# Will this change to a Trainium2 kernel pass its check?

The kernel runs 3 model parts in a row (pythia1b, helium, granmoe) on the 8 cores of one Trainium2 chip. It is written with Tile and Bass and kept as a source tree under src/, which a build step joins into one file. The check builds it, runs it in the instruction-level simulator with the race detector on, and compares the outputs with a reference. The source before the change passes.

## The change

~~~diff
--- a/src/granmoe/body.py
+++ b/src/granmoe/body.py
@@ -7,15 +7,14 @@
 from src.pythia1b import finish as p_finish
 from src.pythia1b import second
 FILL = 2
-def decode(k, lane_1, meanwhile):
+def decode(k, lane_1):
     k.act.preload_act_table_set("natural_log_exp_and_others")
     late, lane_0 = second.down_late(k, (0, 1, 2, 3)), h_finish.fold_on_dve(k, 0)
     values = prepare.sort_values(k)
     squared = project.inputs(k, 6)
     take(lane_1)
     h_body.send_lane(k, 1)
-    meanwhile(k)
-    project.root(k, 7, squared)
+    project.root(k, 4, squared)
     projected = project.products(k, 5)
     take(late, FILL)
     project.keep(k, 5, projected)
@@ -27,13 +26,13 @@
     take(values)
     take(lane_0)
     folded = h_finish.fold(k, 1, 0)
-    attend.sums(k, (6, 7), powers)
+    attend.sums(k, (6, 5), powers)
     halves = [(slice(96 * n, 96 * n + 96), k.a[f"rows_h{n}"][:, :OWN]) for n in range(2)]
     k.pieces_h = to_rows(k, k.a["own_h"], halves, 2, ("act", "dve"), folded, k.folded_h)
-    mixed = attend.mix(k, 5)
+    mixed = attend.mix(k, 1)
     k.part_z = attend.output(k, 4, mixed)
     finish.residual(k, 6)
 def late_rows(k):
-    p_finish.open_late(k, (5, 7))
-    k.pieces_late = p_finish.rows_late(k, (5, 7))
+    p_finish.open_late(k, (5, 0))
+    k.pieces_late = p_finish.rows_late(k, (5, 0))
 
--- a/src/helium/body.py
+++ b/src/helium/body.py
@@ -1,10 +1,12 @@
 from src.common import exchange
 from src.common.exchange import arrival, sent
 from src.common.fold import to_rows
-from src.common.shapes import EARLY
+from src.common.shapes import EARLY, OWN
 from src.helium import down, gate_up, norm
 from src.pythia1b import finish
 DOWN_BANKS = (0, 1, 2, 3)
+EARLY_BANK = 7
+LAST_BANK = 7
 def squares(k, lane):
     norm.squares(k, lane, sent(k, "part_b0"), sent(k, "part_b1"))
 def inputs(k):
@@ -15,7 +17,9 @@
 def gate_and_up(k):
     k.joined, k.gated = [None] * 7, [None] * 7
     k.act.preload_act_table_set("natural_log_exp_and_others")
+    opened = finish.residual(k, "early", EARLY_BANK)
     filled = gate_up.together(k, (0, 1, 2))
+    folded_early = finish.fold_early(k, EARLY_BANK, opened)
     norm.root(k, 1)
     k.act.preload_act_table_set("silu_and_others")
     gate_up.scale(k, 0, filled)
@@ -23,19 +27,21 @@
     for f in range(4):
         gate_up.join(k, f)
         gate_up.scale(k, f + 2, filled if f == 0 else gate_up.single(k, f + 2))
+        if f == 1:
+            early_rows(k, folded_early)
     gate_up.join(k, 4)
     gate_up.join(k, 5)
     gate_up.scale(k, 6, gate_up.single(k, 6))
     gate_up.join(k, 6)
     k.gate_up_done = k.now("pe")
+def early_rows(k, folded):
+    (k.piece_early,) = to_rows(k, k.a["own_early"], [(slice(0, EARLY), k.a["rows_early"][:, :OWN])], EARLY_BANK, ("act",), folded)
 def down_first(k):
     for d in range(3):
         down.product(k, d, DOWN_BANKS[d], range(6))
-    opened = finish.residual(k, "early", 4)
     for d in range(8):
-        bank = DOWN_BANKS[d % 4]
+        bank = LAST_BANK if d == 7 else DOWN_BANKS[d % 4]
         down.keep_part(k, d, bank, down.product(k, d, bank, range(6, 7) if d < 3 else range(7)), "act")
-    k.folded_early = finish.fold_early(k, 4, opened)
 def down_lane(k, lane):
     for n, d in enumerate(range(8 + lane, 16, 2)):
         bank = DOWN_BANKS[n % 4]
@@ -44,6 +50,4 @@
 def send_lane(k, lane):
     send = exchange.lane_of(k.a["send_h"], lane)
     exchange.scatter(k, f"part_h{lane}", send, k.a[f"recv_h{lane}"], k.now("act"), k.now("dve"), arrival(k, "gated"))
-def early_rows(k):
-    (k.piece_early,) = to_rows(k, k.a["own_early"], [(slice(0, EARLY), k.a["piece_early"])], 5, ("act",), k.folded_early)
 
--- a/src/pythia1b/plan.py
+++ b/src/pythia1b/plan.py
@@ -29,16 +29,15 @@
     ("recv_y0", "act", 6144, (P, 8, HALF), BF16, "down_b", "gate_up"),
     ("recv_y1", "act", 9216, (P, 8, HALF), BF16, "down_b", "gate_up"),
     ("send_early", "w1", 56832, (P, TILES, EARLY), BF16, "down_b", "hdown"),
-    ("recv_early", "act", 16896, (P, 8, 2 * EARLY), BF16, "down_b", "hdown"),
+    ("recv_early", "act", 16896, (P, 8, 2 * EARLY), BF16, "down_b", "gate_up"),
     ("send_late", "w1", 26624, (P, TILES, LATE), BF16, "hdown", "decode"),
     ("recv_late", "w1", 42496, (P, 8, 2 * LATE), BF16, "hdown", "decode"),
     ("own_b", "const", 4096, (P, 2, HALF), BF16, "down_b", "decode"),
-    ("own_early", "const", 4864, (P, 2, EARLY), BF16, "hdown", "decode"),
+    ("own_early", "const", 4864, (P, 2, EARLY), BF16, "gate_up", "gate_up"),
     ("fold_tmp", "act", 12288, (P, 2, 2 * EARLY), F32, "down_b", "decode"),
     ("piece_b", "act", 67712, (96, 2, OWN), BF16, "down_a", "hdown"),
-    ("piece_early", "w1", 37376, (P, OWN), BF16, "hdown", "decode"),
     ("rows_b", "act", 36864, (96, 2, 2048), BF16, "down_a", "gate_up"),
-    ("rows_early", "w1", 28672, (P, 2048), BF16, "hdown", "final"),
+    ("rows_early", "act", 45056, (P, 2048), BF16, "gate_up", "gate_up"),
     ("rows_late", "w1", 32768, (LATE, 2048), BF16, "hdown", "final"),
     ("gains", "const", 0, (P, 88), F32, "front", "final"),
     ("rows_8", "const", 4096, (9, 1024), BF16, "front", "front"),
--- a/src/schedule.py
+++ b/src/schedule.py
@@ -20,18 +20,18 @@
         layer_two(k)
         finish_first(k, section)
         store.rows_landed(k, section, "rows_b")
+        store.rows_landed(k, section, "rows_early")
     store.prompt_b(k)
+    store.prompt_early(k)
     with k.open("second") as section:
         forget_first(k)
         end_of_layer_two(k)
         layer_three(k)
-        store.rows_landed(k, section, "rows_early")
         section.finish("rows_h0", k.pieces_h[0])
         section.finish("rows_h1", k.pieces_h[1])
         section.finish("g_part recv_z", k.part_z)
         section.finish("g_rows", k.residual_kept)
         section.finish("rows_late", *k.pieces_late)
-    store.prompt_early(k)
     stored(k, "rows_h0", store.helium_0)
     stored(k, "rows_h1", store.helium_1)
     stored(k, "rows_late", store.prompt_late)
@@ -51,7 +51,6 @@
     section.finish("hid_a", k.hid_ready[0, 7])
     section.finish("mix_t", k.mixed)
     section.finish("own_b", k.folded_b)
-    section.finish("own_early", k.folded_early)
     section.finish("f_q f_k f_v", k.weights_folded)
     section.finish("keys_t", k.keys_repeated)
     section.finish("recv_y0 recv_y1", k.h_in_ready[1, 7])
@@ -64,7 +63,7 @@
     section.finish_loads("g_wo")
 def forget_first(k):
     k.hid_ready, k.joined = {key: None for key in k.hid_ready}, [None] * 7
-    k.mixed = k.folded_early = k.keys_repeated = k.cleared = k.kept = None
+    k.mixed = k.keys_repeated = k.cleared = k.kept = None
 def stored(k, rows, out):
     with k.open(rows) as section:
         store.rows_landed(k, section, rows)
@@ -103,6 +102,7 @@
     h_body.inputs(k)
     exchange.signal(k, "read", k.kept, *k.squared, k.h_in_ready[1, 7])
     h_body.gate_and_up(k)
+    exchange.to_root(k, [from_first_columns(k, "rows_early", k.piece_early, arrival(k, "y1"))])
     exchange.signal(k, "gated", k.gate_up_done)
     prepare.clear_parts(k)
     h_body.down_first(k)
@@ -111,14 +111,10 @@
     k.stream.feed(g_load.past(k, "v_past", "v_stage"))
     take(h_body.down_lane(k, 0))
     h_body.send_lane(k, 0)
-    h_body.early_rows(k)
-def early_rows_to_root(k):
-    early = exchange.Job("rows_early", [row_transfer(k.a["piece_early"], k.a["rows_early"])], (k.piece_early, arrival(k, "gated")))
-    exchange.to_root(k, [early])
 def layer_three(k):
     lane_1 = h_body.down_lane(k, 1)
     take(lane_1, 2)
-    g_body.decode(k, lane_1, early_rows_to_root)
+    g_body.decode(k, lane_1)
     second.send_late(k, k.late_parts, arrival(k, "gated"))
     g_body.late_rows(k)
     z = exchange.Job("z", [(lambda rank: k.a["recv_z"][:, rank, :], k.a["g_part"])], (k.part_z,), from_root=False)
~~~

## Review

The diff moves the early fold from down_first and its transpose into rows from end_of_layer_two into gate_and_up, moves the row transfer from layer three to just after gate_and_up in layer_two, moves rows_early from zone w1 to act, changes the phases of own_early, and changes PSUM bank numbers. Which tiles does the memory plan place at the new offsets, and over which sections do they live?

~~~text
$ cat -n src/pythia1b/plan.py | sed -n '1,80p'
1	from src.common.arena import BF16, F32
2	from src.common.shapes import EARLY, HALF, LATE, OWN, P, T, TILES
3	BUFFERS = [
4	    ("x", "w1", 0, (P, 3, 2048), BF16, "front", "front"),
5	    ("w_v", "w1", 12288, (P, 2, 2048), BF16, "front", "qk"),
6	    ("w_q", "w1", 20480, (P, 2, 2048), BF16, "front", "qk"),
7	    ("w_k", "w1", 28672, (P, 2, 2048), BF16, "front", "qk"),
8	    ("h_a", "w1", 36864, (P, TILES, T), BF16, "front", "qk"),
9	    ("h_m", "w1", 49280, (P, TILES, T), BF16, "front", "up"),
10	    ("w_up", "w2", 0, (P, 2, 8192), BF16, "front", "up"),
11	    ("w_o", "w3", 0, (P, 2, 2048), BF16, "front", "decode"),
12	    ("w_down", "w3", 8192, (P, 8, 2048), BF16, "front", "decode"),
13	    ("hid_b", "act", 0, (P, 8, HALF), BF16, "attend", "down_b"),
14	    ("hid_a", "act", 3072, (P, 8, HALF), BF16, "up", "decode"),
15	    ("q_t", "act", 6144, (P, 2, T), BF16, "qk", "attend"),
16	    ("k_t", "act", 7680, (P, 2, T), BF16, "qk", "attend"),
17	    ("trig_raw", "act", 9216, (32, 2, T // 32, 32), BF16, "front", "qk"),
18	    ("junk", "act", 12288, (P, 2048), BF16, "front", "front"),
19	    ("v_r", "act", 13824, (P, 3, OWN), BF16, "qk", "attend"),
20	    ("probs", "act", 11520, (P, 3, T), BF16, "attend", "attend"),
21	    ("probs_t", "act", 9216, (P, 3, T), BF16, "attend", "attend"),
22	    ("mix_t", "act", 15360, (P, 2, T), BF16, "attend", "decode"),
23	    ("rope_tab", "act", 16896, (64, 2, T), BF16, "front", "attend"),
24	    ("rope_tmp", "act", 18432, (64, 2, T), F32, "attend", "attend"),
25	    ("x_own", "act", 66176, (P, 3, OWN), BF16, "front", "decode"),
26	    ("send_b", "act", 21504, (P, TILES, HALF), BF16, "down_b", "down_a"),
27	    ("recv_b0", "act", 27648, (P, 8, HALF), BF16, "front", "down_a"),
28	    ("recv_b1", "act", 30720, (P, 8, HALF), BF16, "front", "down_a"),
29	    ("recv_y0", "act", 6144, (P, 8, HALF), BF16, "down_b", "gate_up"),
30	    ("recv_y1", "act", 9216, (P, 8, HALF), BF16, "down_b", "gate_up"),
31	    ("send_early", "w1", 56832, (P, TILES, EARLY), BF16, "down_b", "hdown"),
32	    ("recv_early", "act", 16896, (P, 8, 2 * EARLY), BF16, "down_b", "hdown"),
33	    ("send_late", "w1", 26624, (P, TILES, LATE), BF16, "hdown", "decode"),
34	    ("recv_late", "w1", 42496, (P, 8, 2 * LATE), BF16, "hdown", "decode"),
35	    ("own_b", "const", 4096, (P, 2, HALF), BF16, "down_b", "decode"),
36	    ("own_early", "const", 4864, (P, 2, EARLY), BF16, "hdown", "decode"),
37	    ("fold_tmp", "act", 12288, (P, 2, 2 * EARLY), F32, "down_b", "decode"),
38	    ("piece_b", "act", 67712, (96, 2, OWN), BF16, "down_a", "hdown"),
39	    ("piece_early", "w1", 37376, (P, OWN), BF16, "hdown", "decode"),
40	    ("rows_b", "act", 36864, (96, 2, 2048), BF16, "down_a", "gate_up"),
41	    ("rows_early", "w1", 28672, (P, 2048), BF16, "hdown", "final"),
42	    ("rows_late", "w1", 32768, (LATE, 2048), BF16, "hdown", "final"),
43	    ("gains", "const", 0, (P, 88), F32, "front", "final"),
44	    ("rows_8", "const", 4096, (9, 1024), BF16, "front", "front"),
45	    ("rows_1", "const", 352, (4, P), BF16, "front", "front"),
46	    ("rows_2", "act", 68736, (15, OWN), BF16, "front", "decode"),
47	    ("pick_biases", "act", 69248, (3, P), BF16, "front", "decode"),
48	    ("bias", "const", 928, (P, 20), F32, "front", "final"),
49	    ("stats", "const", 1024, (P, 3, 24), F32, "front", "front"),
50	    ("moments", "const", 1312, (P, 3, 2), F32, "front", "front"),
51	    ("norm_scale", "const", 1344, (P, 3), F32, "front", "front"),
52	    ("act_sums", "const", 1376, (P, 4), F32, "front", "front"),
53	    ("row_max", "const", 1408, (P, 3, 2), F32, "front", "down_a"),
54	    ("row_sum", "const", 1440, (P, 3, 2), F32, "front", "down_a"),
55	]
56	GAIN_A, BIAS_A, GAIN_M, BIAS_M, GAIN_H, GAIN_G = 0, 16, 32, 48, 64, 80
57	B_Q, B_K, B_V, B_O, B_DOWN, B_UP, B_OUT = 0, 2, 4, 6, 8, 10, 18
~~~

The printed plan places rows_b at act 36864 with two rows of 2048 BF16, so it ends at 45056, where the changed rows_early begins. Which other entries of the whole source tree lie in the act arena, at which offsets and for which sections?

~~~text
$ grep -rnE '"act", [0-9]+, \(' src
src/pythia1b/plan.py:13:    ("hid_b", "act", 0, (P, 8, HALF), BF16, "attend", "down_b"),
src/pythia1b/plan.py:14:    ("hid_a", "act", 3072, (P, 8, HALF), BF16, "up", "decode"),
src/pythia1b/plan.py:15:    ("q_t", "act", 6144, (P, 2, T), BF16, "qk", "attend"),
src/pythia1b/plan.py:16:    ("k_t", "act", 7680, (P, 2, T), BF16, "qk", "attend"),
src/pythia1b/plan.py:17:    ("trig_raw", "act", 9216, (32, 2, T // 32, 32), BF16, "front", "qk"),
src/pythia1b/plan.py:18:    ("junk", "act", 12288, (P, 2048), BF16, "front", "front"),
src/pythia1b/plan.py:19:    ("v_r", "act", 13824, (P, 3, OWN), BF16, "qk", "attend"),
src/pythia1b/plan.py:20:    ("probs", "act", 11520, (P, 3, T), BF16, "attend", "attend"),
src/pythia1b/plan.py:21:    ("probs_t", "act", 9216, (P, 3, T), BF16, "attend", "attend"),
src/pythia1b/plan.py:22:    ("mix_t", "act", 15360, (P, 2, T), BF16, "attend", "decode"),
src/pythia1b/plan.py:23:    ("rope_tab", "act", 16896, (64, 2, T), BF16, "front", "attend"),
src/pythia1b/plan.py:24:    ("rope_tmp", "act", 18432, (64, 2, T), F32, "attend", "attend"),
src/pythia1b/plan.py:25:    ("x_own", "act", 66176, (P, 3, OWN), BF16, "front", "decode"),
src/pythia1b/plan.py:26:    ("send_b", "act", 21504, (P, TILES, HALF), BF16, "down_b", "down_a"),
src/pythia1b/plan.py:27:    ("recv_b0", "act", 27648, (P, 8, HALF), BF16, "front", "down_a"),
src/pythia1b/plan.py:28:    ("recv_b1", "act", 30720, (P, 8, HALF), BF16, "front", "down_a"),
src/pythia1b/plan.py:29:    ("recv_y0", "act", 6144, (P, 8, HALF), BF16, "down_b", "gate_up"),
src/pythia1b/plan.py:30:    ("recv_y1", "act", 9216, (P, 8, HALF), BF16, "down_b", "gate_up"),
src/pythia1b/plan.py:32:    ("recv_early", "act", 16896, (P, 8, 2 * EARLY), BF16, "down_b", "hdown"),
src/pythia1b/plan.py:37:    ("fold_tmp", "act", 12288, (P, 2, 2 * EARLY), F32, "down_b", "decode"),
src/pythia1b/plan.py:38:    ("piece_b", "act", 67712, (96, 2, OWN), BF16, "down_a", "hdown"),
src/pythia1b/plan.py:40:    ("rows_b", "act", 36864, (96, 2, 2048), BF16, "down_a", "gate_up"),
src/pythia1b/plan.py:46:    ("rows_2", "act", 68736, (15, OWN), BF16, "front", "decode"),
src/pythia1b/plan.py:47:    ("pick_biases", "act", 69248, (3, P), BF16, "front", "decode"),
src/granmoe/plan.py:6:    ("k_past", "act", 36864, (ROWS, SEQS, LANES * HEAD), BF16, "front", "down_b"),
src/granmoe/plan.py:7:    ("v_stage", "act", 36864, (ROWS, SEQS, LANES * HEAD), BF16, "hdown", "decode"),
src/granmoe/plan.py:9:    ("g_wq", "act", 49152, (P, TILES, 2 * HEAD), BF16, "front", "up"),
src/granmoe/plan.py:10:    ("g_wk", "act", 51200, (P, TILES, HEAD), BF16, "front", "up"),
src/granmoe/plan.py:11:    ("g_wv", "act", 52224, (P, TILES, HEAD), BF16, "front", "up"),
src/granmoe/plan.py:12:    ("f_tmp", "act", 53248, (P, 2, TILES * HEAD), F32, "front", "up"),
src/granmoe/plan.py:14:    ("keys_t", "act", 49152, (P, PAIRS, COLUMNS), BF16, "down_b", "decode"),
src/granmoe/plan.py:15:    ("f_q", "act", 57984, (P, TILES, 2, 2 * HEAD), BF16, "front", "decode"),
src/granmoe/plan.py:16:    ("f_k", "act", 62080, (P, TILES, 2 * HEAD), BF16, "front", "decode"),
src/granmoe/plan.py:17:    ("f_v", "act", 64128, (P, TILES, 2 * HEAD), BF16, "front", "decode"),
src/helium/plan.py:9:    ("h_sq", "act", 21504, (P, 2, 8, HALF), BF16, "gate_up", "gate_up"),
src/helium/plan.py:10:    ("h_in0", "act", 27648, (P, 8, HALF), BF16, "gate_up", "gate_up"),
src/helium/plan.py:11:    ("h_in1", "act", 30720, (P, 8, HALF), BF16, "gate_up", "gate_up"),
src/helium/plan.py:12:    ("h_hid", "act", 0, (P, 7, HALF), BF16, "gate_up", "hdown"),
src/helium/plan.py:13:    ("h_root", "act", 14336, (P, HALF), F32, "gate_up", "gate_up"),
src/helium/plan.py:14:    ("h_tmp0", "act", 33792, (P, 2, HALF), F32, "gate_up", "gate_up"),
(46 lines in all)
~~~

The act list was cut at 40 of 46 lines, but it shows v_stage at act 36864 from hdown and k_past there until down_b. What does src/schedule.py print of the order of sections, the finish lines and the stores that the diff moves?

~~~text
$ cat -n src/schedule.py | sed -n '1,75p'
1	from src.common import consts, exchange, store, vectors
2	from src.common.exchange import arrival, row_transfer, sent
3	from src.common.kit import take
4	from src.common.shapes import OWN
5	from src.granmoe import body as g_body
6	from src.granmoe import finish as g_finish
7	from src.granmoe import load as g_load
8	from src.granmoe import prepare
9	from src.granmoe import project
10	from src.helium import body as h_body
11	from src.helium import load as h_load
12	from src.pythia1b import load, norm, prompt, second
13	def run(k):
14	    with k.open("constants", ends=("pool",)):
15	        consts.emit(k)
16	        norm.constants(k)
17	        prepare.constants(k)
18	    with k.open("first") as section:
19	        layer_one(k)
20	        layer_two(k)
21	        finish_first(k, section)
22	        store.rows_landed(k, section, "rows_b")
23	    store.prompt_b(k)
24	    with k.open("second") as section:
25	        forget_first(k)
26	        end_of_layer_two(k)
27	        layer_three(k)
28	        store.rows_landed(k, section, "rows_early")
29	        section.finish("rows_h0", k.pieces_h[0])
30	        section.finish("rows_h1", k.pieces_h[1])
31	        section.finish("g_part recv_z", k.part_z)
32	        section.finish("g_rows", k.residual_kept)
33	        section.finish("rows_late", *k.pieces_late)
34	    store.prompt_early(k)
35	    stored(k, "rows_h0", store.helium_0)
36	    stored(k, "rows_h1", store.helium_1)
37	    stored(k, "rows_late", store.prompt_late)
38	    with k.open("final"):
39	        g_finish.fold(k, 1)
40	        exchange.all_sent(k)
41	    store.decoded(k)
42	def finish_first(k, section):
43	    section.finish("hid_b", k.keys_read)
44	    section.finish("h_hid h_root", k.joined[6])
45	    section.finish("h_down w_o w_down", k.now("pe"))
46	    for bank in k.banks[:4]:
47	        section.finish(f"bank{bank.number}", *bank.free)
48	    section.finish("x w_v w_q w_k h_a h_m w_up", k.up_done)
49	    section.finish("w_gate h_up_lo h_up_hi h_in0 h_in1 recv_b0 recv_b1", k.gate_up_done)
50	    section.finish("k_past", k.keys_read)
51	    section.finish("hid_a", k.hid_ready[0, 7])
52	    section.finish("mix_t", k.mixed)
53	    section.finish("own_b", k.folded_b)
54	    section.finish("own_early", k.folded_early)
55	    section.finish("f_q f_k f_v", k.weights_folded)
56	    section.finish("keys_t", k.keys_repeated)
57	    section.finish("recv_y0 recv_y1", k.h_in_ready[1, 7])
58	    section.finish("y_last", k.kept)
59	    section.finish("send_h recv_x", k.now("act"))
60	    section.finish("recv_z", k.parts_cleared)
61	    section.finish("g_x g_mix", k.cleared)
62	    section.finish("x_own", k.small["rest"].now())
63	    section.finish("rows_2", k.small["biases"].now())
64	    section.finish_loads("g_wo")
65	def forget_first(k):
66	    k.hid_ready, k.joined = {key: None for key in k.hid_ready}, [None] * 7
67	    k.mixed = k.folded_early = k.keys_repeated = k.cleared = k.kept = None
68	def stored(k, rows, out):
69	    with k.open(rows) as section:
70	        store.rows_landed(k, section, rows)
71	    out(k)
72	def layer_one(k):
73	    for sp_half, act_half in zip(load.prompt(k, 0), load.prompt(k, 1)):
74	        k.stream.load(k.sp, *sp_half)
75	        k.stream.load(k.act, *act_half)
~~~

The schedule shows the first section ending with rows_landed for rows_b. What do the following lines run before and after gate_and_up?

~~~text
$ cat -n src/schedule.py | sed -n '76,150p'
76	    vectors.load_gains(k)
77	    vectors.load_small(k)
78	    k.stream.feed(load.projections(k) + load.up(k) + load.out(k))
79	    vectors.load_own(k)
80	    k.stream.feed(g_load.projections(k) + g_load.past(k, "k_past", "k_past"))
81	    prompt.projections(k, prompt.front(k))
82	    k.stream.feed(h_load.gate(k) + h_load.up_low(k), k.k_filled)
83	    prompt.attention_and_up(k)
84	    k.hold(k.pool, k.softmax_done)
85	    project.clear(k)
86	    second.up_first_half(k)
87	    k.stream.feed(h_load.up_high(k), k.up_done)
88	    second.down_second_half(k)
89	    second.turn_keys(k)
90	    k.folded_b = [second.gather_half_b(k, lane) for lane in range(2)][-1]
91	    prepare.repeat_keys(k)
92	    second.down_early(k, range(0, 16, 2))
93	    second.turn_half_b(k, second.RESIDUAL_BANK)
94	    halves = [row_transfer(k.a["piece_b"][:, n, :], k.a["rows_b"][:, n]) for n in range(2)]
95	    exchange.to_root(k, [exchange.Job("rows_b", halves, (*k.pieces_b, arrival(k, "y1")))])
96	    second.send_early(k)
97	    k.stream.feed(h_load.down(k) + g_load.output(k), arrival(k, "y1"), sent(k, "y1"), sent(k, "rows_b"))
98	    project.keep_residual(k)
99	    prepare.load_library(k)
100	    h_body.squares(k, 0)
101	    h_body.squares(k, 1)
102	def layer_two(k):
103	    h_body.inputs(k)
104	    exchange.signal(k, "read", k.kept, *k.squared, k.h_in_ready[1, 7])
105	    h_body.gate_and_up(k)
106	    exchange.signal(k, "gated", k.gate_up_done)
107	    prepare.clear_parts(k)
108	    h_body.down_first(k)
109	    exchange.gather(k, "x", k.a["send_x"], k.a["recv_x"], k.shared, arrival(k, "read"))
110	def end_of_layer_two(k):
111	    k.stream.feed(g_load.past(k, "v_past", "v_stage"))
112	    take(h_body.down_lane(k, 0))
113	    h_body.send_lane(k, 0)
114	    h_body.early_rows(k)
115	def early_rows_to_root(k):
116	    early = exchange.Job("rows_early", [row_transfer(k.a["piece_early"], k.a["rows_early"])], (k.piece_early, arrival(k, "gated")))
117	    exchange.to_root(k, [early])
118	def layer_three(k):
119	    lane_1 = h_body.down_lane(k, 1)
120	    take(lane_1, 2)
121	    g_body.decode(k, lane_1, early_rows_to_root)
122	    second.send_late(k, k.late_parts, arrival(k, "gated"))
123	    g_body.late_rows(k)
124	    z = exchange.Job("z", [(lambda rank: k.a["recv_z"][:, rank, :], k.a["g_part"])], (k.part_z,), from_root=False)
125	    rows = [from_first_columns(k, f"rows_h{n}", k.pieces_h[n]) for n in range(2)]
126	    exchange.to_root(k, [*rows, z, from_first_columns(k, "rows_late", *k.pieces_late)])
127	def from_first_columns(k, rows, *ready):
128	    return exchange.Job(rows, [row_transfer(k.a[rows][:, :OWN], k.a[rows])], ready, from_root=False)
~~~

What do the functions sent, arrival, signal, scatter and to_root of the exchange module wait on and count?

~~~text
$ cat -n src/common/exchange.py | sed -n '1,80p'
1	from typing import NamedTuple
2	from concourse.libnrt import PhysicalAddress
3	from concourse.replica_groups import get_dma_mask_from_physical, logical_to_physical_core_id
4	from src.common.order import Mark
5	from src.common.shapes import CORES, OWN
6	NODE_CORES, ALL_ENGINES = 128, 16
7	class Port:
8	    def __init__(self, k, name):
9	        self.arrived, self.sent = (k.tc.alloc_semaphore(f"{kind}_{name}") for kind in ("arrived", "sent"))
10	        self.total, self.own = 0, k.pool.remote_dma_broadcast_local_sem_inc
11	def _open(k, name, after):
12	    port = k.ports[name] = Port(k, name)
13	    k.hold(k.pool, *after)
14	    return port
15	def _send(k, name, out, in_, after, **pattern):
16	    port = _open(k, name, after)
17	    inst = k.pool.remote_dma_broadcast_einops(out, in_, port.arrived, port.sent, **pattern)
18	    port.total = inst.ins.remote_sem_inc()
19	class Job(NamedTuple):
20	    name: str
21	    transfers: list
22	    after: tuple
23	    from_root: bool = True
24	def to_root(k, jobs):
25	    ports = [Port(k, job.name) for job in jobs]
26	    for port, job in zip(ports, jobs):
27	        senders = range(0 if job.from_root else 1, CORES)
28	        port.total, port.own = sum(_engines(r) for r in senders) * len(job.transfers), ALL_ENGINES * len(job.transfers)
29	        k.ports[job.name] = port
30	    for arm in k.pool.switch_core_id(n=NODE_CORES):
31	        rank = arm.logical % CORES
32	        root = PhysicalAddress.from_phys(logical_to_physical_core_id(arm.logical - rank))
33	        mask = get_dma_mask_from_physical(arm.pa.phys, root.phys)
34	        assert mask.bit_count() == _engines(rank)
35	        for port, job in zip(ports, jobs):
36	            for mark in job.after:
37	                k.pool.wait_ge(mark.sem, mark.value)
38	            sent = 0
39	            if rank or job.from_root:
40	                for to, source in job.transfers:
41	                    k.pool.remote_dma(to(rank), source, port.arrived, port.sent, root.pnc, root.rid, mask)
42	                    sent += _engines(rank)
43	            if rank:
44	                k.pool.sem_inc(port.arrived, port.total)
45	            if sent < port.own:
46	                k.pool.sem_inc(port.sent, port.own - sent)
47	def all_sent(k):
48	    for name in k.ports:
49	        k.hold(k.pool, sent(k, name))
50	def _engines(rank):
51	    return ALL_ENGINES if rank < CORES // 2 else 8
52	def arrival(k, name):
53	    return Mark(k.ports[name].arrived, k.ports[name].total, None)
54	def sent(k, name):
55	    return Mark(k.ports[name].sent, k.ports[name].own, None)
56	def signal(k, name, *after):
57	    port = _open(k, name, after)
58	    inst = k.pool.remote_sem_update_broadcast(port.arrived, port.sent)
59	    port.total = inst.ins.remote_sem_inc()
60	def scatter(k, name, send, recv, *after):
61	    _send(k, name, recv, send, after, rearrange="R p S t -> S p R t")
62	def lane_of(ap, lane):
63	    return ap.rearrange("p (i j) t -> p j i t", j=2)[:, lane]
64	def both_lanes(ap):
65	    return ap.rearrange("p (i j) t -> p i (j t)", j=2)
66	def gather(k, name, mine, every, *after):
67	    _send(k, name, every, mine, after, repeat="R p f -> S p R f")
68	def row_transfer(piece, rows):
69	    return lambda rank: rows[:, rank * OWN : (rank + 1) * OWN], piece
~~~

How do rows_landed, prompt_early and prompt_b wait for rows and read them in the store module?

~~~text
$ cat -n src/common/store.py | sed -n '1,70p'
1	from src.common.exchange import arrival
2	from src.common.shapes import EARLY, HALF
3	from src.granmoe.config import PADDED, SEQS
4	def rows_landed(k, section, rows, *more):
5	    k.hold(k.sp, arrival(k, rows), *more)
6	    k.sp.clobber_nop([k.sp.lower_ap(k.a[rows])])
7	    section.finish(rows, k.done("sp", k.sp.nop()))
8	def _rows(k, out, rows):
9	    k.sp.dma_start(out=out, in_=rows, cond=k.is_root)
10	def prompt_b(k):
11	    _rows(k, k.outs[0][HALF:, :].rearrange("(n p) d -> p n d", p=96), k.a["rows_b"])
12	def prompt_early(k):
13	    _rows(k, k.outs[0][:EARLY, :], k.a["rows_early"])
14	def prompt_late(k):
15	    _rows(k, k.outs[0][EARLY:HALF, :], k.a["rows_late"])
16	def helium_0(k):
17	    _rows(k, k.outs[1][:96, :], k.a["rows_h0"])
18	def helium_1(k):
19	    _rows(k, k.outs[1][96:, :], k.a["rows_h1"])
20	def decoded(k):
21	    for i in range(4):
22	        (k.act, k.sp)[i % 2].dma_start(out=k.outs[2][:, 256 * i : 256 * i + 256], in_=k.a["g_out"][PADDED * i : PADDED * i + SEQS, :])
~~~

The store and exchange lines show that on ranks other than the root the pool raises the arrived count by port.total itself right after issuing remote_dma, while sent counts the transfer. The hazards are the source columns of rows_early against v_stage, the own_early and fold_tmp bytes, and the pool and sp order. Which code of src calls sent( or all_sent?

~~~text
$ grep -rnE 'sent\(|clobber|wait_ge|class |def (hold|release|bank|done|now|open|finish|feed|load|finish_loads)\(' src/
src/schedule.py:40:        exchange.all_sent(k)
src/schedule.py:97:    k.stream.feed(h_load.down(k) + g_load.output(k), arrival(k, "y1"), sent(k, "y1"), sent(k, "rows_b"))
src/common/kit.py:7:class Kit:
src/common/kit.py:20:    def open(self, name, ends=("pe", "act", "dve")):
src/common/kit.py:22:    def hold(self, engine, *marks):
src/common/kit.py:24:    def done(self, engine, inst):
src/common/kit.py:30:    def now(self, engine):
src/common/kit.py:32:    def bank(self, number):
src/common/kit.py:35:    def release(self, number, *marks):
src/common/arena.py:10:class Buffer:
src/common/arena.py:20:class Arena:
src/common/stream.py:3:class Stream:
src/common/stream.py:7:    def load(self, queue, name, out, in_, *after):
src/common/stream.py:16:    def feed(self, loads, *after):
src/common/order.py:3:class Mark(NamedTuple):
src/common/order.py:7:class Count:
src/common/order.py:14:    def now(self):
src/common/order.py:16:class Bank:
src/common/order.py:19:class Past(dict):
src/common/order.py:22:class Section:
src/common/order.py:25:    def finish(self, names, *marks):
src/common/order.py:28:    def finish_loads(self, names):
src/common/order.py:69:def hold(k, engine, marks):
src/common/order.py:76:            engine.wait_ge(mark.sem, mark.value)
src/common/exchange.py:7:class Port:
src/common/exchange.py:19:class Job(NamedTuple):
src/common/exchange.py:37:                k.pool.wait_ge(mark.sem, mark.value)
src/common/exchange.py:47:def all_sent(k):
src/common/exchange.py:49:        k.hold(k.pool, sent(k, name))
src/common/exchange.py:54:def sent(k, name):
src/common/store.py:6:    k.sp.clobber_nop([k.sp.lower_ap(k.a[rows])])
src/build.py:43:class Module:
src/build.py:112:            self.edit(n.lineno, line.index(n.name.encode(), line.index(b"class " if isinstance(n, ast.ClassDef) else b"def ", n.col_offset) + 4), n.name, self.prefix + n.name)
src/build.py:158:def load(name):
src/helium/body.py:9:    norm.squares(k, lane, sent(k, "part_b0"), sent(k, "part_b1"))
~~~

The sent list shows one feed and one squares call, with no rows_early in it. How does the arena module turn offsets and sections into memory, and what does it check of overlaps?

~~~text
$ cat -n src/common/arena.py | sed -n '1,80p'
1	import math
2	from contextlib import contextmanager
3	from concourse import mybir
4	BF16, F32 = mybir.dt.bfloat16, mybir.dt.float32
5	WIDTH = {BF16: 2, F32: 4}
6	PHASES = ("front", "qk", "attend", "up", "down_b", "down_a", "gate_up", "hdown", "decode", "final")
7	ZONES = {"const": (0, 6656), "w1": (6656, 61568), "w2": (68224, 32768), "w3": (100992, 40960), "act": (141952, 70400)}
8	TOTAL = 212736
9	BANKS = 8
10	class Buffer:
11	    def __init__(self, name, zone, offset, shape, dtype, first, last):
12	        self.name, self.shape, self.dtype = name, shape, dtype
13	        self.bytes = math.prod(shape[1:]) * WIDTH[dtype]
14	        self.start = ZONES[zone][0] + offset
15	        self.span = range(PHASES.index(first), PHASES.index(last) + 1)
16	        assert offset % 32 == 0 and offset + self.bytes <= ZONES[zone][1], f"{name}: does not fit its zone"
17	    def clashes(self, other):
18	        bytes_meet = self.start < other.start + other.bytes and other.start < self.start + self.bytes
19	        return bytes_meet and self.span.start < other.span.stop and other.span.start < self.span.stop
20	class Arena:
21	    def __init__(self, nc, base, banks, plans):
22	        self.nc, self.base, self.bank = nc, base, banks
23	        self.buffers = {}
24	        for plan in plans:
25	            for row in plan:
26	                new = Buffer(*row)
27	                assert new.name not in self.buffers, f"{new.name}: placed twice"
28	                for old in self.buffers.values():
29	                    assert not new.clashes(old), f"{new.name} and {old.name} share bytes in one phase"
30	                self.buffers[new.name] = new
31	        self.tensors, self.touched = {}, set()
32	    def __getitem__(self, name):
33	        self.touched.add(name)
34	        return self.whole(name)
35	    def whole(self, name):
36	        if name.startswith("bank"):
37	            return self.bank[int(name[4:])][:, :]
38	        if name not in self.tensors:
39	            b = self.buffers[name]
40	            self.tensors[name] = self.nc.alloc_sbuf_tensor_at(name, list(b.shape), b.dtype, offset=self.base + b.start)
41	        return self.tensors[name][tuple(slice(None) for _ in self.buffers[name].shape)]
42	    def f32(self, bank, parts, *dims):
43	        self.touched.add(f"bank{bank}")
44	        flat = self.bank[bank][:parts, : math.prod(dims)]
45	        return _shaped(flat, dims)
46	    def bf16(self, bank, parts, *dims):
47	        self.touched.add(f"bank{bank}")
48	        n = math.prod(dims)
49	        flat = self.bank[bank][:parts, : (n + 1) // 2].bitcast(BF16)
50	        return _shaped(flat[:, :n], dims)
51	def _shaped(flat, dims):
52	    if len(dims) == 1:
53	        return flat
54	    names = "abcd"[: len(dims)]
55	    pattern = f"p ({' '.join(names)}) -> p {' '.join(names)}"
56	    return flat.rearrange(pattern, **dict(zip(names[1:], dims[1:])))
57	@contextmanager
58	def open_arena(nc, plans):
59	    from contextlib import ExitStack
60	    with ExitStack() as stack:
61	        base = -(-nc.sbuf_base // 32) * 32
62	        stack.enter_context(nc.sbuf_tensor("arena_slab", [128, TOTAL // 4], F32))
63	        banks = [stack.enter_context(nc.psum_tensor(f"bank{b}", [128, 512], F32)) for b in range(BANKS)]
64	        yield Arena(nc, base, banks, plans)
~~~

The arena asserts disjoint bytes per phase, and v_stage begins at act 36864 in hdown, above which rows_early lies in gate_up only. How do sections, hold, finish and bank track past users in the order module?

~~~text
$ cat -n src/common/order.py | sed -n '1,80p'
1	from typing import NamedTuple
2	ENGINES = ("pe", "act", "dve", "pool", "sp")
3	class Mark(NamedTuple):
4	    sem: object
5	    value: int
6	    section: str | None
7	class Count:
8	    def __init__(self, k, name, step=1):
9	        self.k, self.sem, self.step, self.value = k, k.tc.alloc_semaphore(name), step, 0
10	    def mark(self, inst):
11	        inst.then_inc(self.sem, self.step)
12	        self.value += self.step
13	        return self.now()
14	    def now(self):
15	        return Mark(self.sem, self.value, self.k.section.name)
16	class Bank:
17	    def __init__(self, number):
18	        self.number, self.free = number, ()
19	class Past(dict):
20	    def __missing__(self, name):
21	        return None
22	class Section:
23	    def __init__(self, k, name, ends):
24	        self.k, self.name, self.ends, self.finished = k, name, ends, {}
25	    def finish(self, names, *marks):
26	        for name in names.split():
27	            self.finished[name] = marks
28	    def finish_loads(self, names):
29	        for name in names.split():
30	            self.finished[name] = self.k.stream.marks(name)
31	    def __enter__(self):
32	        k = self.k
33	        assert k.section is None
34	        k.section, k.seen = self, {}
35	        for count in k.all_counts():
36	            count.value = 0
37	        for bank in k.banks:
38	            bank.free = ()
39	        k.a.touched.clear()
40	        k.loaded = Past()
41	        self.done = {}
42	        k.tc.no_sync_barrier()
43	        self.critical = k.tc.tile_critical(name=self.name, done=self.done)
44	        self.critical.__enter__()
45	        return self
46	    def __exit__(self, kind, value, trace):
47	        k = self.k
48	        if kind is None:
49	            self.list_done()
50	        k.section = None
51	        stop = self.critical.__exit__(kind, value, trace)
52	        if kind is None:
53	            k.tc.no_sync_barrier()
54	        return stop
55	    def list_done(self):
56	        k = self.k
57	        ends = [k.counts[name].now() for name in self.ends if k.counts[name].value]
58	        lists = {(m.sem, m.value): [] for marks in self.finished.values() for m in marks}
59	        free = {f"bank{b.number}": b.free for b in k.banks}
60	        for name in sorted(k.a.touched):
61	            marks = self.finished.get(name) or free.get(name) or ends
62	            for mark in marks:
63	                assert mark.section == self.name, f"{name}: finished at a mark of section {mark.section}"
64	                lists.setdefault((mark.sem, mark.value), []).append(k.a.whole(name))
65	        for c in k.all_counts():
66	            if c.value:
67	                lists.setdefault((c.sem, c.value), [])
68	        self.done.update(lists)
69	def hold(k, engine, marks):
70	    for mark in marks:
71	        if mark is None:
72	            continue
73	        assert mark.section in (None, k.section.name), f"a mark of section {mark.section} is waited for in {k.section.name}"
74	        key = (id(engine), id(mark.sem))
75	        if k.seen.get(key, 0) < mark.value:
76	            engine.wait_ge(mark.sem, mark.value)
77	            k.seen[key] = mark.value
~~~

Sections hold their done marks per touched tensor, so rows_early passes on at the sp nop, which follows arrival of rows_early; sent of rows_early is held in all_sent. Which queue does feed use, and what waits does a load get in the stream module?

~~~text
$ cat -n src/common/stream.py | sed -n '1,40p'
1	from src.common.order import Count
2	SLOTS = 8
3	class Stream:
4	    def __init__(self, k):
5	        self.k, self.next = k, 0
6	        self.slots = [Count(k, f"stream_{n}", step=16) for n in range(SLOTS)]
7	    def load(self, queue, name, out, in_, *after):
8	        k, slot = self.k, self.slots[self.next % SLOTS]
9	        self.next += 1
10	        k.hold(queue, *after)
11	        if slot.value:
12	            k.hold(queue, slot.now())
13	        k.loaded[name] = slot.mark(queue.dma_start(out=out, in_=in_))
14	    def marks(self, name):
15	        return [mark for part, mark in self.k.loaded.items() if part.rstrip("0123456789") == name]
16	    def feed(self, loads, *after):
17	        for name, out, in_ in loads:
18	            self.load(self.k.sp, name, out, in_, *after)
~~~

What are the constants of granmoe's config, so that the bytes of v_stage can be computed?

~~~text
$ grep -rnE = src/granmoe/config.py
1:SEQS = 24
2:PAIRS = 12
3:PAST = 320
4:LANES = 4
5:ROWS = 80
6:NEW = 80
7:COLUMNS = 368
8:HEAD = 64
9:TURNED = 32
10:TILES = 8
11:WIDTH = 1024
12:SCORE_SCALE = 0.125
13:RESIDUAL = 0.22
14:PADDED = 32
~~~

The config shows SEQS 24, LANES 4 and HEAD 64, so v_stage takes 24 x 4 x 64 x 2 bytes = 12288 from act 36864 to 49152, covering rows_early at 45056 on 80 partitions. How does to_rows in the fold module take its bank, wait for the folded mark and release the bank?

~~~text
$ cat -n src/common/fold.py | sed -n '1,50p'
1	from src.common.kit import ALU
2	from src.common.shapes import CORES, P
3	def add_parts(k, out, recv):
4	    for r in range(CORES):
5	        last = k.pe.matmul(out, k.a["ident"], recv[:, r, :], start=False, stop=r == CORES - 1, skip_group_check=True)
6	    return k.done("pe", last)
7	def sum_parts(k, recv):
8	    width = recv.shape[-1]
9	    tmp = k.a["fold_tmp"][:, :, :width]
10	    pairs = recv.rearrange("p (q r) t -> p q r t", r=2)
11	    k.hold(k.dve, k.now("dve"))
12	    yield k.settle("dve", k.dve.tensor_tensor(tmp, pairs[:, 0], pairs[:, 1], ALU.add))
13	    for q in range(2, CORES // 2):
14	        yield k.settle("dve", k.dve.tensor_tensor(tmp, tmp, pairs[:, q], ALU.add))
15	    yield k.settle("dve", k.dve.tensor_tensor(tmp[:, 0, :], tmp[:, 0, :], tmp[:, 1, :], ALU.add))
16	def to_rows(k, own, pieces, bank, engines, *ready):
17	    n, one = pieces[0][0].stop - pieces[0][0].start, len(set(engines)) == 1
18	    banks = [bank if one else bank + m for m in range(len(pieces))]
19	    for b in set(banks):
20	        k.bank(b)
21	    k.hold(k.pe, *ready)
22	    outs = [k.a.bf16(bank, n, len(pieces), 2, P)[:, m] if one else k.a.bf16(banks[m], n, 2, P) for m in range(len(pieces))]
23	    turned, marks = [], []
24	    for (tokens, _), out in zip(pieces, outs):
25	        for j in range(2):
26	            last = k.pe.transpose(out[:, j, :], own[:, j, tokens], k.a["ident"])
27	        turned.append(k.done("pe", last))
28	    for m, (_, piece) in enumerate(pieces):
29	        on, copy = (k.dve, k.dve.tensor_copy) if engines[m] == "dve" else (k.act, k.act.copy)
30	        k.hold(on, turned[-1 if one else m])
31	        marks.append(k.done(engines[m], copy(piece.rearrange("p (q j) -> p j q", j=2), outs[m])))
32	    for b in set(banks):
33	        k.release(b, marks[-1] if one else marks[banks.index(b)])
34	    return marks
~~~

The fold module opens bank 7 and releases it after the copy on the act engine. Two hazards stay unguarded in the lines read: the root's own columns of rows_early against the store, and the sender's columns against v_stage. Does the check report either one as a data race?

## Verdict

1. The change folds the early rows in gate_and_up, copies each core's piece into rows_early[:, :OWN] at act 45056, sends it from there on ranks 1 to 7, and ends "first" with rows_landed.
2. Before, the piece lay in piece_early, and the root received its own columns by remote_dma, so arrival counted them. from_first_columns has from_root=False: arrival now counts ranks 1 to 7 (exchange.py 27, 39).
3. Root: rows_landed holds SP for that arrival (store.py 5), then lists rows_early finished at the SP nop, replacing the default ends (order.py 61). piece_early, the ACT mark, is held by the pool, whose arm at rank 0 raises sent only (45-46). In the lines read, nothing orders prompt_early's read behind the ACT copy.
4. Senders: the pool raises its own arrived after issue (43-44). v_stage, act 36864 + 12288 = 49152, covers the source columns on 80 partitions, and sent of rows_early is held in all_sent. The load can overwrite a source still being read.
5. Placement: arena.py 29 asserts disjoint bytes per phase.
6. Heaviest: 3 and 4, two unordered accesses to rows_early bytes: likely a data race.

Forecast: data race.

## The check

~~~text
tile_stack_pythia1b_helium_granmoe.py: 42 modules, 1681 lines
E   concourse.bass_interp.WorkerRaceCondition: Worker process crashed during simulation: 2 (exit code 1), 3 (exit code 1), 4 (exit code 1), 5 (exit code 1), 6 (exit code 1), 7 (exit code 1), 8 (exit code 1)
E   Worker 2 raised bass_rust.RaceCondition: Single-core race (core 1)
E   WRITE(timed_kernel/v_stage_3901) without proper synchronization with prior op READ(timed_kernel/rows_early_2926) that updates sent_rows_early to 16, but this WRITE only waited on sent_rows_early >= 0. The prior op reads the source of core 1's remote-DMA group 8: 0 of 1 directions arrived. Both are SDMA packets (numbered per (queue, engine) ring, over the whole run, in the order their producers registered them): prior is packets on hostgen queue block 1 (after this core's REBASE #1) engines 0,1,2,3,4,5,6,7,8,9,10,11,12,13,14,15 (#8 on engine 0); current is packets on HWDGE queue of SP (qSPDynamicHW) engines 0,1,2,3,4,5,6,7,8,9,10,11,12,13,14,15 (#54 on engine 0): different DMA queues, and nothing but a waited semaphore orders packets across queues. Remedy: wait the earlier DMA's semaphore before issuing the later one.
E   Prior Instruction I-3086 :  PL RemoteDMAHostgenTriggerAnt wait:S[arrived_y1]>=16 out=[dt.bfloat16@timed_kernel/rows_early_2926_set+256:[[2048, 128], [1, 256]]] in=[dt.bfloat16@timed_kernel/rows_early_2926_set:[[2048, 128], [1, 256]]] local_sem_update=SyncUpdate(sync_type='semaphore', id=133, ant_name='sent_rows_early', update_mode='sem-add-imm', update_value=16, update_reg=None) dma_engine_masks=[65535] alu_ops=[0] n_srcs=[1] n_dsts=[1] dst_core_ids=[4] dst_routing_ids=[0] dst_write_sems=[132] dst_write_sem_names=['arrived_rows_early'] src_core_ids=[256] src_read_sems=[256] src_read_sem_names=['']  layer=timed_kernel
E   Current Instruction I-3902 :  SP DMACopy wait:S[DMAHW0_88]>=16 out=[dt.bfloat16@timed_kernel/v_stage_3901_set:[[6144, 80], [256, 24], [1, 256]]] in=[dt.bfloat16@granmoe_v_past_set:[[256, 80], [20480, 24], [1, 256]]] queue=qSPDynamicHW mode=Copy oob_is_err=True cce_op=AluOpType.bypass single_packet=False ant_dge_precooked=True  update:S[stream_2]+=16 layer=timed_kernel
E   Prior READ AP: PhysicalAccessPattern(ap=[[2048, 128], [1, 256]], offset=0, dtype=dt.bfloat16, dynamic_ap_info=None, memref='timed_kernel/rows_early_2926', memsetref='timed_kernel/rows_early_2926_set', shape_register=None, bass_ap=None)
E   Current WRITE AP: PhysicalAccessPattern(ap=[[6144, 80], [256, 24], [1, 256]], offset=0, dtype=dt.bfloat16, dynamic_ap_info=None, memref='timed_kernel/v_stage_3901', memsetref='timed_kernel/v_stage_3901_set', shape_register=None, bass_ap=None)
E   Shadow view of prior READ:1457
E   Shadow view of current WRITE:690
E   Prior Instruction Traceback:
E     File "test_sim_stack_pythia1b_helium_granmoe.py", line 1161, in test_tile_stack_pythia1b_helium_granmoe
E       _rtest()
E     File "test_sim_stack_pythia1b_helium_granmoe.py", line 867, in test_tile_stack_pythia1b_helium_granmoe
E       _ret = tile_stack_pythia1b_helium_granmoe_kernel(tc, ins, outs)
E     File "src/main.py:23, in tile_stack_pythia1b_helium_granmoe_kernel
E       schedule__run(k)
E     File "src/schedule.py:20, in schedule__run
E       schedule__layer_two(k)
E     File "src/schedule.py:105, in schedule__layer_two
E       common_exchange__to_root(k, [schedule__from_first_columns(k, "rows_early", k.piece_early, common_exchange__arrival(k, "y1"))])
E     File "src/common/exchange.py:41, in common_exchange__to_root
E       k.pool.remote_dma(to(rank), source, port.arrived, port.sent, root.pnc, root.rid, mask)
E   Current Instruction Traceback:
E     File "test_sim_stack_pythia1b_helium_granmoe.py", line 1161, in test_tile_stack_pythia1b_helium_granmoe
E       _rtest()
E     File "test_sim_stack_pythia1b_helium_granmoe.py", line 867, in test_tile_stack_pythia1b_helium_granmoe
E       _ret = tile_stack_pythia1b_helium_granmoe_kernel(tc, ins, outs)
E     File "src/main.py:23, in tile_stack_pythia1b_helium_granmoe_kernel
E       schedule__run(k)
E     File "src/schedule.py:28, in schedule__run
E       schedule__end_of_layer_two(k)
E     File "src/schedule.py:111, in schedule__end_of_layer_two
E       k.stream.feed(granmoe_load__past(k, "v_past", "v_stage"))
E     File "src/common/stream.py:18, in feed
E       self.load(self.k.sp, name, out, in_, *after)
E     File "src/common/stream.py:13, in load
E       k.loaded[name] = slot.mark(queue.dma_start(out=out, in_=in_))
E   caused by RuntimeError: in instruction I-3902: OpDebugInfo(OpDebugInfoData { op_name: None, tensorizer_id: None, filename: Some("tile_stack_pythia1b_helium_granmoe.py"), lineno: Some(159), bass_funcname: Some("common_stream__Stream.load"), kernel_name: Some("test_tile_stack_pythia1b_helium_granmoe:timed_kernel"), 
E   (The other workers' errors are in this exception's `raised`, and on stderr.)
1 failed
~~~

## Finding the cause

The check named the hazard on core 1: the v_stage load writes bytes that remote DMA I-3086 still reads, with sent_rows_early waited at 0 only. rows_landed takes further marks in its argument more. Where do the changed lines call rows_landed?

~~~text
$ grep -rnE 'rows_landed\(|v_stage|sent_rows_early' src
src/schedule.py:22:        store.rows_landed(k, section, "rows_b")
src/schedule.py:23:        store.rows_landed(k, section, "rows_early")
src/schedule.py:69:        store.rows_landed(k, section, rows)
src/schedule.py:111:    k.stream.feed(g_load.past(k, "v_past", "v_stage"))
src/common/store.py:4:def rows_landed(k, section, rows, *more):
src/granmoe/plan.py:7:    ("v_stage", "act", 36864, (ROWS, SEQS, LANES * HEAD), BF16, "hdown", "decode"),
src/granmoe/prepare.py:45:        k.hold(k.dve, k.loaded["v_stage"])
src/granmoe/prepare.py:46:        source = k.a["v_stage"].rearrange("p b (l e) -> p l b e", l=LANES)[:, lane]
~~~

Which races do the other workers name in the log, and does worker 1 report one on rows_early?

~~~text
$ grep -rnE 'Worker [0-9]+ raised|without proper synchronization|potentially conflicting' check.log
465:E   Worker 2 raised bass_rust.RaceCondition: Single-core race (core 1)
466:E   WRITE(timed_kernel/v_stage_3901) without proper synchronization with prior op READ(timed_kernel/rows_early_2926) that updates sent_rows_early to 16, but this WRITE only waited on sent_rows_early >= 0. The prior op reads the source of core 1's remote-DMA group 8: 0 of 1 directions arrived. Both are SDMA packets
~~~

The log prints one race, that of worker 2 (core 1): v_stage writing over the rows_early source with sent_rows_early waited at 0. The errors of workers 3 to 8 are not printed, and worker 1 is not in those lines. rows_landed accepts further marks, and schedule.py line 23 gives it none. Does a hold on sent of rows_early there, before the SP nop that finishes rows_early, order both the load and the root's store?

The message names the write of v_stage (schedule.py 111, SP queue) against remote DMA I-3086's read of rows_early (schedule.py 105), whose completion raises sent_rows_early. from_first_columns makes rows_early[:, :OWN] the source, and v_stage covers those bytes on 80 partitions. On ranks 1 to 7 the pool raises arrived_rows_early itself after issuing the DMA (exchange.py 43-44), so rows_landed at schedule.py 23 passes while the source is still being read, marks rows_early finished, and the load starts. The change set this off by replacing piece_early with rows_early's own columns without adding a wait on sent. At the root the pool raises sent by 16 only behind piece_early, so the same wait also orders the store behind the ACT copy.

~~~diff
--- a/src/schedule.py
+++ b/src/schedule.py
@@ -20,7 +20,7 @@
         layer_two(k)
         finish_first(k, section)
         store.rows_landed(k, section, "rows_b")
-        store.rows_landed(k, section, "rows_early")
+        store.rows_landed(k, section, "rows_early", sent(k, "rows_early"))
     store.prompt_b(k)
     store.prompt_early(k)
     with k.open("second") as section:
~~~

The check likely passes. SP reaches the nop on each core behind sent_rows_early at 16, so v_stage's load follows the source read on ranks 1 to 7 and the root's store follows the ACT copy. The wait likely closes no cycle.

~~~text
tile_stack_pythia1b_helium_granmoe.py: 42 modules, 1681 lines
Relative error of output 0 in the simulator: 4.123e-03
Relative error of output 1 in the simulator: 4.885e-03
Relative error of output 2 in the simulator: 4.939e-03
1 passed
~~~

## Why

The change sends rows_early from its own first columns, at act 45056, and v_stage covers those bytes on 80 partitions. On ranks 1 to 7, to_root in src/common/exchange.py raises arrived_rows_early itself after issuing the transfer, so rows_landed could pass and the SP queue could load v_stage over a source still being read. The check printed this race for core 1, with sent_rows_early waited at 0. With sent(k, "rows_early") added to rows_landed in src/schedule.py, it passed. Whether the root's store also raced with the ACT copy, the runs do not isolate: the same wait covers it.

To carry away: in these runs the load over a row transfer's source raced where SP had waited for that transfer's arrived count but not its sent count, and passed where SP waited for both.

Read before the verdict: src/pythia1b/plan.py:1-80, src/schedule.py:1-75, src/schedule.py:76-150, src/common/exchange.py:1-80, src/common/store.py:1-70, src/common/arena.py:1-80, src/common/order.py:1-80, src/common/stream.py:1-40, src/common/fold.py:1-50.
